# Will this change to a Trainium2 kernel pass its check?

The kernel runs 3 model parts in a row (amd135, samvit, qwen05) on the 8 cores of one Trainium2 chip. It is written with Tile and Bass and kept as a source tree under src/, which a build step joins into one file. The check builds it, runs it in the instruction-level simulator with the race detector on, and compares the outputs with a reference. The source before the change passes.

## The change

~~~diff
--- a/src/amd135/attend.py
+++ b/src/amd135/attend.py
@@ -31,8 +31,7 @@
     todo = chunks(k)
     done = attention.finished(k, todo, [k.sb.mask_half])
     with k.tc.tile_critical(name=f"amd{layer}_attend", done=done):
-        for piece in loads:
-            stream.issue(k, piece, done)
+        stream.refill(k, loads, done)
         attention.pe(k, todo, ORDER)
         attention.act(k, todo)
         attention.dve(k, todo)
--- a/src/amd135/config.py
+++ b/src/amd135/config.py
@@ -1,8 +1,8 @@
 WIDTH = 768
 PIECES = 4
 EPS = 1e-6
-GAIN_A = (0, 12)
-GAIN_M = (6, 18)
+GAIN_A = (0, 6)
+GAIN_M = (12, 18)
 ORDER = [step for steps in (
     "s0 s1 s2 s3 s4 r0 s5 k0 k1 m0 k2 m1 k3 m2 s6 m3 s7 r1 k4 k5 s8 m4 k6 m5 k7 m6 s9 k8 m7 k9 m8 s10 k10 m9 k11 m10 s11 m11 "
     "r2 k12 k13 m12 k14 m13 k15 m14 k16 m15 k17 m16 k18 m17 k19 m18 m19",
--- a/src/amd135/feed.py
+++ b/src/amd135/feed.py
@@ -50,11 +50,6 @@
     for i, bank in enumerate(DOWN):
         nc.vector.wait_ge(s.down_done, 2 * (PIECES - 1) + i + 1)
         outproj.residual(k, bank, i, s.summed_f, sb.xb, not last)
-def sp(k, loads, done):
-    for piece, signal, count in loads:
-        if signal is not None:
-            k.nc.sync.wait_ge(signal, count)
-        stream.issue(k, piece, done)
 def run(k, layer, w, loads, last):
     s, sb, bank = k.s, k.sb, k.whole
     st, gain = sb.stats_m, sb.gains[:, GAIN_M[layer] : GAIN_M[layer] + 6]
@@ -80,5 +75,5 @@
         act(k, st)
         norm.scale(k, st, WIDTH, EPS, True)
         dve(k, st, gain, last)
-        sp(k, loads, done)
+        stream.refill(k, loads, done)
 
--- a/src/amd135/heads.py
+++ b/src/amd135/heads.py
@@ -9,8 +9,7 @@
     done[(s.operand, 2)] += [sb.gains[:], sb.minus_half[:]]
     done |= {(s.squared, 1): [], (s.scaled, 1): [], (s.pool_step, 1): [], (s.flipped, 2): []}
     with k.tc.tile_critical(name=f"amd{layer}_heads", done=done):
-        for piece in loads:
-            stream.issue(k, piece, done)
+        stream.refill(k, loads, done)
         for i in range(2):
             norm.flip_blocks(k, sb.xb, i, 6 + i)
         norm.square(k, sb.x[:], sb.xn[:, 0:768], st)
--- a/src/common/arena.py
+++ b/src/common/arena.py
@@ -39,7 +39,8 @@
     "mask_half": ([128, 320], BF),
     "cos": ([128, 2, 32], BF),
     "sin": ([128, 2, 32], BF),
-    "gains_raw": ([64, 128], BF),
+    "gains_raw": ([24, 128], BF),
+    "gains_late": ([38, 128], BF),
     "gains": ([128, 64], F32),
     "rows": ([65, 2560], BF),
     "qwen_rows": ([1, 1152], BF),
--- a/src/common/consts.py
+++ b/src/common/consts.py
@@ -24,15 +24,14 @@
     nc.gpsimd.dma_start(out=sb.mask_half[:], in_=half_d[bass.ds(k.odd, 1), :, :].rearrange("o p f -> (o p) f"))
     nc.vector.memset(sb.ones[:], 1.0)
     nc.vector.memset(sb.minus_half[:], -0.5)
-def load_gains(k, vectors):
+def load_gains(k, raw, queue, vectors):
+    for src, at in vectors:
+        n = src.size() // 128
+        flat = src if len(src.shape) == 1 else src.flatten()
+        queue.dma_start(out=raw[at : at + n, :], in_=flat.rearrange("(n p) -> n p", p=128))
+def gains_to_columns(k, raw, n, first, bank):
     nc, sb = k.nc, k.sb
-    nc.vector.memset(sb.gains_raw[:], 0.0)
-    for src, at in vectors:
-        n = src.shape[0] // 128
-        nc.scalar.dma_start(out=sb.gains_raw[at : at + n, :], in_=src.rearrange("(n p) -> n p", p=128))
-def gains_to_columns(k):
-    nc, sb = k.nc, k.sb
-    ps = k.banks[5][:, 0:32].bitcast(BF)
-    nc.tensor.transpose(ps, sb.gains_raw[:], sb.ident[0:64, 0:64])
-    nc.vector.tensor_copy(sb.gains[:], ps)
+    ps = k.banks[bank][:, 0 : n // 2].bitcast(BF)
+    nc.tensor.transpose(ps, raw[0:n, :], sb.ident[0:n, 0:n])
+    nc.vector.tensor_copy(sb.gains[:, first : first + n], ps)
 
--- a/src/common/exchange.py
+++ b/src/common/exchange.py
@@ -3,9 +3,9 @@
 SLOTS = 5
 def open_exchange(k, shared, sems):
     return k.tc.collective(replica_groups=GROUP, shared_outs=[t[:] for t in shared], sems=sems)
-def open_attention(k):
+def open_attention(k, more=()):
     sb = k.sb
-    return open_exchange(k, [sb.keys, sb.queries, sb.vals, sb.mixF, sb.mixH], SLOTS)
+    return open_exchange(k, [sb.keys, sb.queries, sb.vals, sb.mixF, sb.mixH, *more], SLOTS + len(more))
 def send(cc, slot, out, src, pattern, acquire, repeat=False):
     how = {"repeat": pattern} if repeat else {"rearrange": pattern}
     inc = cc.remote_dma_broadcast_einops(out, src, remote_sem=cc.sems[slot], **how)
--- a/src/common/stream.py
+++ b/src/common/stream.py
@@ -17,14 +17,16 @@
         (lambda t: t[0:64, 0:4, :], heads[:, :, 0, :]), (lambda t: t[64:128, 0:4, :], heads[:, :, 2, :]),
         (lambda t: t[0:64, 4:6, :], heads[:, 0:4:2, 1, :]), (lambda t: t[64:128, 4:6, :], heads[:, 1:4:2, 1, :]),
     ]
-def start(k, name, pieces):
+def start(k, name, loads):
     done = {}
     with k.tc.tile_critical(name=name, done=done):
-        for piece in pieces:
-            issue(k, piece, done)
-def issue(k, piece, done):
-    sem = k.s.ring[piece.place]
-    for out, src in piece.loads:
-        k.nc.sync.dma_start(out=out, in_=src).then_inc(sem, 16)
-    done[(sem, 16 * len(piece.loads))] = [piece[:]]
+        refill(k, loads, done)
+def refill(k, loads, done):
+    for piece, signal, count in loads:
+        if signal is not None:
+            k.nc.sync.wait_ge(signal, count)
+        sem = k.s.ring[piece.place]
+        for out, src in piece.loads:
+            k.nc.sync.dma_start(out=out, in_=src).then_inc(sem, 16)
+        done[(sem, 16 * len(piece.loads))] = [piece[:]]
 
--- a/src/samvit/attend.py
+++ b/src/samvit/attend.py
@@ -27,8 +27,7 @@
     todo = chunks(k)
     done = attention.finished(k, todo, [k.sb.pos_full, k.sb.pos_half])
     with k.tc.tile_critical(name="sam_attend", done=done):
-        for piece in loads:
-            stream.issue(k, piece, done)
+        stream.refill(k, loads, done)
         attention.pe(k, todo, ORDER)
         attention.act(k, todo)
         attention.dve(k, todo)
--- a/src/samvit/feed.py
+++ b/src/samvit/feed.py
@@ -54,7 +54,7 @@
     for i, bank in enumerate(DOWN):
         nc.vector.wait_ge(s.down_done, 2 * (PIECES - 1) + i + 1)
         outproj.residual(k, bank, i, s.summed_f, sb.xb, False)
-def run(k, w):
+def run(k, w, loads):
     s, sb, bank = k.s, k.sb, k.whole
     st = sb.stats_m
     gain, bias = (sb.gains[:, c : c + 6] for c in (GAIN_M, BIAS_M))
@@ -75,6 +75,7 @@
         (s.summed_f, 2): [sb.x[:], sb.xb[:], bank[6], bank[7]],
     }
     with k.tc.tile_critical(name="sam_feed", done=done):
+        stream.refill(k, loads, done)
         pe(k, w)
         act(k)
         norm.deviation_scale(k, st, EPS)
--- a/src/samvit/heads.py
+++ b/src/samvit/heads.py
@@ -11,8 +11,7 @@
     done[(s.turned, 4)] += [sb.x[:]]
     done |= {(s.aggregated, 2): [], (s.squared, 1): [], (s.scaled, 1): [], (s.pool_step, 1): [], (s.centered, 2): [sb.xb[:]], (s.flipped, 2): []}
     with k.tc.tile_critical(name="sam_heads", done=done):
-        for piece in loads:
-            stream.issue(k, piece, done)
+        stream.refill(k, loads, done)
         norm.moments(k, sb.xb, st)
         norm.deviation_scale(k, st, EPS)
         norm.center(k, sb.xb, xn, st)
--- a/src/schedule.py
+++ b/src/schedule.py
@@ -18,73 +18,83 @@
 from src.qwen05 import load as qwen_load
 from src.qwen05.plan import open_plan
 IN_ORDER = {mybir.EngineType.PE, mybir.EngineType.Activation, mybir.EngineType.SP, mybir.EngineType.Pool}
-def gains(ins):
-    out = []
-    for layer in range(2):
-        out.append((ins["amd135_g_a"][layer, :], amd_config.GAIN_A[layer]))
-        out.append((ins["amd135_g_m"][layer, :], amd_config.GAIN_M[layer]))
-    for name, at in (("g_a", sam_config.GAIN_A), ("b_a", sam_config.BIAS_A), ("g_m", sam_config.GAIN_M), ("b_m", sam_config.BIAS_M)):
-        out.append((ins[f"samvit_{name}"][:], at))
-    out.append((ins["qwen05_g_a"][:], qwen.GAIN_A))
-    out.append((ins["qwen05_g_m"][:], qwen.GAIN_M))
-    return out
-def load_input(k):
+def gains_late(ins):
+    sam = [(ins[f"samvit_{n}"][:], at - 24) for n, at in (("g_a", sam_config.GAIN_A), ("b_a", sam_config.BIAS_A), ("g_m", sam_config.GAIN_M), ("b_m", sam_config.BIAS_M))]
+    return sam + [(ins["qwen05_g_a"][:], qwen.GAIN_A - 24), (ins["qwen05_g_m"][:], qwen.GAIN_M - 24)]
+def prologue(k):
     nc, sb, ins = k.nc, k.sb, k.ins
     nc.scalar.dma_start(out=sb.xb[:], in_=ins["amd135_x"][:, :])
-    consts.load_gains(k, gains(ins))
+    consts.load_gains(k, sb.gains_raw, nc.scalar, [(ins["amd135_g_a"][:, :], 0), (ins["amd135_g_m"][:, :], 12)])
     consts.load_tables(k)
     nc.scalar.dma_start(out=sb.cos[:, 0, :], in_=ins["amd135_cos"][:, :])
     nc.scalar.dma_start(out=sb.sin[:, 1, :], in_=ins["amd135_sin"][:, :])
     nc.vector.tensor_copy(sb.x[:], sb.xb[:])
-    consts.gains_to_columns(k)
+    attention.prepare(k)
+    consts.gains_to_columns(k, sb.gains_raw, 24, 0, 5)
     nc.vector.tensor_copy(sb.cos[:, 1, :], sb.cos[:, 0, :])
     nc.vector.tensor_scalar(sb.sin[:, 0, :], sb.sin[:, 1, :], -1.0, None, OP.mult)
-    attention.prepare(k)
-def store_block(k, out):
-    with exchange.open_exchange(k, [k.sb.gather], 1) as cc:
-        exchange.gather_rows(k, cc, 0, k.sb.xb[:])
+def later_tables(k):
+    consts.load_gains(k, k.sb.gains_late, k.nc.gpsimd, gains_late(k.ins))
+    sam_loads.bias_rows(k)
+    sam_loads.position_biases(k)
+    qwen_load.small_tables(k)
+def store(k, out):
     k.nc.sync.dma_start(out=out[:, :].rearrange("(r p) f -> p r f", r=8), in_=k.sb.gather[:])
-def transformer(k, heads, attend, feed):
-    with exchange.open_attention(k) as cc:
+def transformer(k, heads, attend, feed, shared=(), beside=None, between=None):
+    with exchange.open_attention(k, shared) as cc:
         heads()
         exchange.send_heads(k, cc)
+        if beside:
+            beside(cc)
         attend()
         exchange.send_full_mix(k, cc)
         exchange.send_half_mix(k, cc)
+    if between:
+        between()
     feed()
 def run(tc, ins, outs):
     nc = tc.nc
     arena = open_arena(nc)
     k = SimpleNamespace(tc=tc, nc=nc, ins=ins, outs=outs, arena=arena, sb=arena.sb, banks=arena.banks, whole=arena.whole, s=open_signals(tc))
     a0, a1, w = amd_loads.pieces(k, 0), amd_loads.pieces(k, 1), sam_loads.pieces(k)
+    s = k.s
+    def now(w, *places):
+        return [(w[p], None, 0) for p in places]
+    def heard(w, *places):
+        first, *rest = places
+        return [(w[first], s.scored, 1)] + now(w, *rest)
+    def joined(w, *places):
+        first, *rest = places
+        return [(w[first], s.joined, 2)] + now(w, *rest)
     with tc.manual_schedule(engines=IN_ORDER):
         k.pid = nc.gpsimd.partition_id()
         k.odd = k.pid % 2
-        load_input(k)
-        sam_loads.bias_rows(k)
-        sam_loads.position_biases(k)
-        qwen_load.small_tables(k)
-        s = k.s
-        mlp = list(range(4, 16))
-        def refill(n):
-            out = [(n["o"], s.joined, 2)]
-            for i in range(4):
-                out += [(n[4 + 3 * i], s.gate_done, i + 1), (n[5 + 3 * i], s.up_done, i + 1), (n[6 + 3 * i], s.down_done, 2 * i + 2)]
-            return out
-        stream.start(k, "stream", [a0[p] for p in "kqvo"])
-        transformer(k, lambda: amd_heads.run(k, 0, a0, []),
-                    lambda: amd_attend.run(k, 0, [a0[p] for p in mlp]),
-                    lambda: amd_feed.run(k, 0, a0, [(a1[p], None, 0) for p in "kqv"] + refill(a1), False))
-        transformer(k, lambda: amd_heads.run(k, 1, a1, []),
-                    lambda: amd_attend.run(k, 1, [w[p] for p in "kqv"]),
-                    lambda: amd_feed.run(k, 1, a1, refill(w), True))
-        store_block(k, outs[0])
-        transformer(k, lambda: sam_heads.run(k, w, []), lambda: sam_attend.run(k, []), lambda: sam_feed.run(k, w))
+        prologue(k)
+        stream.start(k, "stream", now(a0, *"kqvo"))
+        transformer(
+            k, lambda: amd_heads.run(k, 0, a0, []),
+            lambda: amd_attend.run(k, 0, heard(a0, *range(4, 12))),
+            lambda: amd_feed.run(k, 0, a0, joined(a0, 12, 13, 14, 15) + now(a1, *"kqvo"), False),
+            beside=lambda cc: later_tables(k), between=lambda: consts.gains_to_columns(k, k.sb.gains_late, 38, 24, 5),
+        )
+        transformer(
+            k, lambda: amd_heads.run(k, 1, a1, now(a1, 4, 5)),
+            lambda: amd_attend.run(k, 1, heard(a1, *range(6, 12))),
+            lambda: amd_feed.run(k, 1, a1, joined(a1, 12, 13, 14, 15) + now(w, *"kqvo"), True),
+        )
+        transformer(
+            k, lambda: sam_heads.run(k, w, now(w, 4, 5)),
+            lambda: sam_attend.run(k, heard(w, 6, 7, 8, 9)),
+            lambda: sam_feed.run(k, w, joined(w, *range(10, 16))),
+            shared=[k.sb.gather], beside=lambda cc: exchange.gather_rows(k, cc, exchange.SLOTS, k.sb.xb[:]), between=lambda: store(k, outs[0]),
+        )
     q = open_plan(k)
     qwen_load.weights(k, q)
     qwen.cache_transposes(k, q)
     qwen.share_input(k, q)
-    store_block(k, outs[1])
+    with exchange.open_exchange(k, [k.sb.gather], 1) as cc:
+        exchange.gather_rows(k, cc, 0, k.sb.xb[:])
+    store(k, outs[1])
     qwen.qkv(k, q)
     qwen.own_tokens(k, q)
     qwen.attention(k, q)
~~~

## Review

The diff removes sp from src/amd135/feed.py and now queues four own-layer pieces behind a wait on s.joined inside that block. Starting from that hunk: which pieces does this feed read, and which semaphores does it wait on?

~~~text
$ cat -n src/amd135/feed.py | sed -n '1,80p'
1	from src.common import mlp, norm, outproj, stream
2	from src.common.mlp import DOWN, EXPAND
3	from src.amd135.config import EPS, GAIN_M, PIECES, WIDTH
4	def pe(k, w):
5	    s, sb = k.s, k.sb
6	    outproj.flip_full(k)
7	    outproj.join(k, w["o"], (0, 1, 2, 3))
8	    outproj.flip_half(k)
9	    outproj.join(k, w["o"], (4, 5), None)
10	    for i in range(2):
11	        k.nc.tensor.wait_ge(s.summed, i + 1)
12	        norm.flip_blocks(k, sb.xn, i, 2 + i)
13	    def both(n):
14	        for i, signal in enumerate((s.gate_done, s.up_done)):
15	            mlp.expand(k, n, w[4 + 3 * n + i], EXPAND[n % 2][i], signal, n == 0 and i == 0)
16	    both(0)
17	    both(1)
18	    mlp.flip_hid(k, 0)
19	    both(2)
20	    mlp.contract(k, 0, w[6], False)
21	    mlp.flip_hid(k, 1)
22	    both(3)
23	    mlp.flip_hid(k, 2)
24	    mlp.contract(k, 1, w[9], False)
25	    mlp.contract(k, 2, w[12], False)
26	    mlp.flip_hid(k, 3)
27	    mlp.contract(k, 3, w[15], True)
28	def act(k, st):
29	    nc, s, sb = k.nc, k.s, k.sb
30	    outproj.mix_operand(k, nc.scalar.copy, nc.scalar.wait_ge, 0)
31	    outproj.mix_operand(k, nc.scalar.copy, nc.scalar.wait_ge, 1)
32	    nc.scalar.wait_ge(s.summed, 2)
33	    norm.square(k, sb.x[:], sb.hid[:].rearrange("p a f -> p (a f)")[:, 0:768], st)
34	    nc.scalar.wait_ge(s.scaled, 1)
35	    for n in range(PIECES):
36	        mlp.bend_gate(k, n, st[:, 3:4])
37	        if n:
38	            mlp.hid_out(k, n - 1)
39	    mlp.hid_out(k, PIECES - 1)
40	def dve(k, st, gain, last):
41	    nc, s, sb = k.nc, k.s, k.sb
42	    for i in range(2):
43	        nc.vector.wait_ge(s.joined, i + 1)
44	        outproj.residual(k, i, i, s.summed, sb.xn)
45	    for i in range(2):
46	        norm.gain_blocks(k, sb.hT2, gain, i, 2 + i)
47	    nc.vector.wait_ge(s.scaled, 1)
48	    for n in range(PIECES):
49	        mlp.gate_times_up(k, n, st[:, 4:5])
50	    for i, bank in enumerate(DOWN):
51	        nc.vector.wait_ge(s.down_done, 2 * (PIECES - 1) + i + 1)
52	        outproj.residual(k, bank, i, s.summed_f, sb.xb, not last)
53	def sp(k, loads, done):
54	    for piece, signal, count in loads:
55	        if signal is not None:
56	            k.nc.sync.wait_ge(signal, count)
57	        stream.issue(k, piece, done)
58	def run(k, layer, w, loads, last):
59	    s, sb, bank = k.s, k.sb, k.whole
60	    st, gain = sb.stats_m, sb.gains[:, GAIN_M[layer] : GAIN_M[layer] + 6]
61	    done = {
62	        (s.mix_flipped, 2): [sb.mixF[:], sb.mixH[:]],
63	        (s.mix_ready, 2): [],
64	        (s.joined, 2): [sb.mixT[:], w["o"][:]],
65	        (s.summed, 2): [],
66	        (s.squared, 1): [], (s.scaled, 1): [sb.minus_half[:]], (s.pool_step, 3): [],
67	        (s.flipped, 2): [sb.xn[:]],
68	        (s.operand, 2): [sb.gains[:]],
69	        (s.gate_done, PIECES): [w[4 + 3 * n][:] for n in range(PIECES)],
70	        (s.up_done, PIECES): [w[5 + 3 * n][:] for n in range(PIECES)] + [sb.hT2[:]],
71	        (s.bent, PIECES): [], (s.bent_twice, PIECES): [],
72	        (s.hid_done, PIECES): [sb.gated[:], st[:], bank[0], bank[2]],
73	        (s.hid_flipped, PIECES): [sb.hid[:], sb.tables[:]],
74	        (s.hid_ready, PIECES): [bank[4], bank[5]],
75	        (s.down_done, 2 * PIECES): [w[6 + 3 * n][:] for n in range(PIECES)] + [sb.hidT[:]],
76	        (s.summed_f, 2): [sb.x[:], sb.xb[:], bank[6], bank[7]],
77	    }
78	    with k.tc.tile_critical(name=f"amd{layer}_feed", done=done):
79	        pe(k, w)
80	        act(k, st)
~~~

Feed's pe reads w[12] through w[15] at lines 15, 25 and 27 without any wait on a ring semaphore in lines 4-27; the expand and contract helpers remain to be read. The diff loads those pieces inside this block. What do stream.py's pieces, places and ring signals look like?

~~~text
$ cat -n src/common/stream.py | sed -n '1,40p'
1	from src.common.arena import ring_piece
2	UNITS = (0, 3, 6, 9) + tuple(range(12, 36, 2))
3	class Piece:
4	    def __init__(self, k, name, place, shape, loads, unit=None):
5	        self.tensor = ring_piece(k.nc, k.arena, name, UNITS[place] if unit is None else unit, shape)
6	        self.place = place
7	        self.loads = [(cut(self.tensor), src) for cut, src in loads]
8	    def __getitem__(self, index):
9	        return self.tensor[index]
10	def rows_of(src):
11	    return src.rearrange("(b p) n -> p b n", p=128)
12	def whole(t):
13	    return t[:]
14	def head_rows(src):
15	    heads = src.rearrange("(j t e) n -> e j t n", j=4, t=3)
16	    return [
17	        (lambda t: t[0:64, 0:4, :], heads[:, :, 0, :]), (lambda t: t[64:128, 0:4, :], heads[:, :, 2, :]),
18	        (lambda t: t[0:64, 4:6, :], heads[:, 0:4:2, 1, :]), (lambda t: t[64:128, 4:6, :], heads[:, 1:4:2, 1, :]),
19	    ]
20	def start(k, name, pieces):
21	    done = {}
22	    with k.tc.tile_critical(name=name, done=done):
23	        for piece in pieces:
24	            issue(k, piece, done)
25	def issue(k, piece, done):
26	    sem = k.s.ring[piece.place]
27	    for out, src in piece.loads:
28	        k.nc.sync.dma_start(out=out, in_=src).then_inc(sem, 16)
29	    done[(sem, 16 * len(piece.loads))] = [piece[:]]
~~~

The same feed lines call expand and contract from the module mlp, which the first import of src/amd135/feed.py places in src/common. Do those helpers wait on the ring semaphore of the piece they are handed, or on other signals only?

~~~text
$ cat -n src/common/mlp.py | sed -n '1,60p'
1	from src.common.kinds import ACT, BF, OP
2	EXPAND, FLIP, DOWN = ((0, 1), (2, 3)), (4, 5), (6, 7)
3	def expand(k, n, w, bank, signal, first_waits, row=None):
4	    nc, sb, s = k.nc, k.sb, k.s
5	    if n >= 2:
6	        nc.tensor.wait_ge(s.hid_done, n - 1)
7	    for b in range(6):
8	        if first_waits and b in (0, 3):
9	            nc.tensor.wait_ge(s.operand, 1 + b // 3)
10	        last = nc.tensor.matmul(k.banks[bank], lhsT=sb.hT2[:, b, :], rhs=w[:, b, :], start=b == 0, stop=b == 5 and row is None)
11	    if row is not None:
12	        p, c = row
13	        last = nc.tensor.matmul(k.banks[bank], lhsT=sb.ones[p : p + 1, :], rhs=sb.rows[p : p + 1, c : c + 512], start=False, stop=True)
14	    last.then_inc(signal, 1)
15	def flip_hid(k, n):
16	    nc, sb, s = k.nc, k.sb, k.s
17	    nc.tensor.wait_ge(s.hid_done, n + 1)
18	    if n >= 2:
19	        nc.tensor.wait_ge(s.hid_ready, n - 1)
20	    ps = k.banks[FLIP[n % 2]][:, 0:256].bitcast(BF)
21	    for b in range(4):
22	        last = nc.tensor.transpose(ps[:, b * 128 : b * 128 + 128], sb.hid[:, n % 2, b * 128 : b * 128 + 128], sb.ident)
23	    last.then_inc(s.hid_flipped, 1)
24	def contract(k, n, w, last_piece, row=None):
25	    nc, sb, s = k.nc, k.sb, k.s
26	    nc.tensor.wait_ge(s.hid_ready, n + 1)
27	    for i, bank in enumerate(DOWN):
28	        c = slice(i * 384, i * 384 + 384)
29	        for b in range(4):
30	            last = nc.tensor.matmul(
31	                k.banks[bank][:, 0:384], lhsT=sb.hidT[:, n % 3, b, :], rhs=w[:, b, c],
32	                start=n == 0 and b == 0, stop=last_piece and b == 3 and row is None,
33	            )
34	        if last_piece and row is not None:
35	            p, at = row
36	            last = nc.tensor.matmul(k.banks[bank][:, 0:384], lhsT=sb.ones[p : p + 1, :], rhs=sb.rows[p : p + 1, at + c.start : at + c.stop], start=False, stop=True)
37	        last.then_inc(s.down_done, 1)
38	def bend_gate(k, n, half_scale):
39	    nc, sb, s = k.nc, k.sb, k.s
40	    nc.scalar.wait_ge(s.gate_done, n + 1)
41	    if n >= 2:
42	        nc.scalar.wait_ge(s.hid_done, n - 1)
43	    nc.scalar.activation(sb.gated[:, n % 2, :], k.banks[EXPAND[n % 2][0]], ACT.Tanh, scale=half_scale).then_inc(s.bent, 1)
44	def hid_out(k, n):
45	    nc, sb, s = k.nc, k.sb, k.s
46	    nc.scalar.wait_ge(s.hid_flipped, n + 1)
47	    ps = k.banks[FLIP[n % 2]][:, 0:256].bitcast(BF)
48	    nc.scalar.copy(sb.hidT[:, n % 3].rearrange("p b t -> p (b t)"), ps).then_inc(s.hid_ready, 1)
49	def gate_times_up(k, n, half_square):
50	    nc, sb, s = k.nc, k.sb, k.s
51	    g, u = (k.banks[b] for b in EXPAND[n % 2])
52	    t = sb.gated[:, n % 2, :]
53	    nc.vector.wait_ge(s.bent, n + 1)
54	    nc.vector.scalar_tensor_tensor(t, t, 1.0, g, OP.add, OP.mult).then_inc(s.bent_twice, 1)
55	    nc.vector.wait_ge(s.bent_twice, n + 1)
56	    nc.vector.wait_ge(s.up_done, n + 1)
57	    if n >= 2:
58	        nc.vector.wait_ge(s.hid_flipped, n - 1)
59	    nc.vector.scalar_tensor_tensor(sb.hid[:, n % 2, :], t, half_square, u, OP.mult, OP.mult).then_inc(s.hid_done, 1)
~~~

The lines showed no ring wait: expand waits on hid_done and operand, contract on hid_ready. Open hazards: feed pieces read before landing; the scored and joined counts on SP; xb under the gather; bank 5 and the gains rows; arena space; SP blocking. Which library lines define tile_critical and its done argument?

~~~text
$ grep -rnE 'tile_critical|_critical\b|wait_critical' lib/concourse
(library or docs, not printed)
~~~

The search pointed to lib/concourse/tile_rust.pyi, whose line 849 defines tile_critical, with line 847 for the data waits beside it. Do those lines show whether the library adds any wait for a transfer and a reader that stand inside one section?

~~~text
$ cat -n lib/concourse/tile_rust.pyi | sed -n '843,920p'
(library or docs, not printed)
~~~

Those stub lines gave only the signature, so they did not show whether a transfer and a reader inside one section get an automatic wait. The pages in docs may state it. Which page lines describe tile_critical, its done argument, and what orders instructions within the body?

~~~text
$ grep -rnE 'tile_critical|done=' docs
(library or docs, not printed)
~~~

The search pointed to docs/trainium-docs/programming-models/02-tile.md, lines 118 to 160, and its line 118 says that a section's body is raw and gets no waits between its own instructions. How do done keys order later sections, and what does the page say of accesses within the section?

~~~text
$ cat -n docs/trainium-docs/programming-models/02-tile.md | sed -n '116,168p'
(library or docs, not printed)
~~~

Lines 118 and 153 answer: with done=, Tile orders the body's instructions behind earlier work that touched their tensors, but puts no wait between two instructions of the body, so feed's transfers of w[12] to w[15] need a kernel wait. The diff also queues ten through fifteen in src/samvit/feed.py. Is stream imported there, and does its pe wait for landing?

~~~text
$ cat -n src/samvit/feed.py | sed -n '1,60p'
1	from src.common import mlp, norm, outproj, stream
2	from src.common.kinds import ACT, BF
3	from src.common.mlp import DOWN, EXPAND, FLIP
4	from src.samvit.config import BIAS_M, EPS, GAIN_M, PIECES, ROW_UP, ROWS
5	def pe(k, w):
6	    s, sb = k.s, k.sb
7	    outproj.flip_full(k)
8	    outproj.join(k, w["o"], (0, 1, 2, 3))
9	    outproj.flip_half(k)
10	    outproj.join(k, w["o"], (4, 5), ROWS["o"])
11	    for i in range(2):
12	        k.nc.tensor.wait_ge(s.centered, i + 1)
13	        norm.flip_blocks(k, sb.xn, i, 2 + i)
14	    def up(n):
15	        mlp.expand(k, n, w[4 + 2 * n], EXPAND[n % 2][0], s.up_done, n == 0, ROW_UP[n])
16	    def down(n):
17	        mlp.contract(k, n, w[5 + 2 * n], n == PIECES - 1, ROWS["down"])
18	    up(0)
19	    up(1)
20	    for n in range(3):
21	        mlp.flip_hid(k, n)
22	        up(n + 2)
23	        down(n)
24	    mlp.flip_hid(k, 3)
25	    up(5)
26	    mlp.flip_hid(k, 4)
27	    down(3)
28	    down(4)
29	    mlp.flip_hid(k, 5)
30	    down(5)
31	def act(k):
32	    nc, s, sb = k.nc, k.s, k.sb
33	    outproj.mix_operand(k, nc.scalar.copy, nc.scalar.wait_ge, 0)
34	    outproj.mix_operand(k, nc.scalar.copy, nc.scalar.wait_ge, 1)
35	    for n in range(PIECES):
36	        nc.scalar.wait_ge(s.up_done, n + 1)
37	        if n >= 2:
38	            nc.scalar.wait_ge(s.hid_flipped, n - 1)
39	        nc.scalar.activation(sb.hid[:, n % 2, :], k.banks[EXPAND[n % 2][0]], ACT.Gelu_apprx_tanh).then_inc(s.hid_done, 1)
40	def dve(k, st, gain, bias):
41	    nc, s, sb = k.nc, k.s, k.sb
42	    for i in range(2):
43	        nc.vector.wait_ge(s.joined, i + 1)
44	        outproj.residual(k, i, i, s.summed)
45	    nc.vector.wait_ge(s.summed, 2)
46	    norm.moments(k, sb.x, st)
47	    norm.center(k, sb.x, sb.xn, st)
48	    for i in range(2):
49	        norm.gain_bias_blocks(k, sb.hT2, gain, bias, i, 2 + i)
50	    for n in range(PIECES):
51	        nc.vector.wait_ge(s.hid_flipped, n + 1)
52	        ps = k.banks[FLIP[n % 2]][:, 0:256].bitcast(BF)
53	        nc.vector.tensor_copy(sb.hidT[:, n % 3].rearrange("p b t -> p (b t)"), ps).then_inc(s.hid_ready, 1)
54	    for i, bank in enumerate(DOWN):
55	        nc.vector.wait_ge(s.down_done, 2 * (PIECES - 1) + i + 1)
56	        outproj.residual(k, bank, i, s.summed_f, sb.xb, False)
57	def run(k, w):
58	    s, sb, bank = k.s, k.sb, k.whole
59	    st = sb.stats_m
60	    gain, bias = (sb.gains[:, c : c + 6] for c in (GAIN_M, BIAS_M))
~~~

stream is imported at line 1, and pe lines 5-30 of src/samvit/feed.py hold no ring wait, though up(3) to down(5) read pieces ten to fifteen. The called helpers could still wait. Across src, where do ring, scored and joined occur, and does any line make an engine wait on ring?

~~~text
$ grep -rnE '\bring\b|\bscored\b|s\.joined|wait_ge\(sem|lower_ap|synchronizes' src
src/samvit/feed.py:43:        nc.vector.wait_ge(s.joined, i + 1)
src/samvit/feed.py:64:        (s.joined, 2): [sb.mixT[:], w["o"][:]],
src/schedule.py:70:            out = [(n["o"], s.joined, 2)]
src/common/stream.py:26:    sem = k.s.ring[piece.place]
src/common/signals.py:5:    "scored maxed rowed row_copied spread raised mixed inverted normed cleared "
src/common/signals.py:12:    s.ring = [tc.alloc_semaphore(f"ring{i}") for i in range(RING)]
src/common/outproj.py:35:            last.then_inc(s.joined, 1)
src/common/attention.py:23:    last.then_inc(s.scored, 1)
src/common/attention.py:26:    nc.vector.wait_ge(s.scored, i + 1)
src/common/attention.py:125:        (s.scored, 12): [],
src/amd135/feed.py:43:        nc.vector.wait_ge(s.joined, i + 1)
src/amd135/feed.py:64:        (s.joined, 2): [sb.mixT[:], w["o"][:]],
~~~

The list answers: ring occurs in src only at stream.py:26 and signals.py:12, and no listed wait names it; scored and joined rise at attention.py:23 and outproj.py:35. The feed hazard thus stands open in both feeds. Which docs lines say how the simulator reports racing or unwritten SBUF reads?

~~~text
$ grep -rnE 'race detector|race_detect|detect_race|uninitiali[sz]ed|unwritten|[Rr]aces? (is|are) (found|reported)' docs
(library or docs, not printed)
~~~

Next is the exchange hunk. In src/common/exchange.py, what orders gather_rows, its slot and its readers?

~~~text
$ cat -n src/common/exchange.py | sed -n '1,60p'
1	from src.common.kinds import CORES
2	GROUP = [list(range(CORES))]
3	SLOTS = 5
4	def open_exchange(k, shared, sems):
5	    return k.tc.collective(replica_groups=GROUP, shared_outs=[t[:] for t in shared], sems=sems)
6	def open_attention(k):
7	    sb = k.sb
8	    return open_exchange(k, [sb.keys, sb.queries, sb.vals, sb.mixF, sb.mixH], SLOTS)
9	def send(cc, slot, out, src, pattern, acquire, repeat=False):
10	    how = {"repeat": pattern} if repeat else {"rearrange": pattern}
11	    inc = cc.remote_dma_broadcast_einops(out, src, remote_sem=cc.sems[slot], **how)
12	    cc.wait_inc(cc.sems[slot], inc, acquire=[acquire])
13	def send_heads(k, cc):
14	    sb = k.sb
15	    keys = "p r s f -> p r (s f)"
16	    send(cc, 0, sb.keys[0:64].rearrange(keys), sb.send_k[:].rearrange(keys), "R p S f -> S p R f", sb.keys[:])
17	    send(cc, 1, sb.queries[0:64], sb.send_q[:], "R p S f -> S p R f", sb.queries[:])
18	    send(cc, 2, sb.vals[:], sb.send_v[:], "R p S f -> S p R f", sb.vals[:])
19	def send_full_mix(k, cc):
20	    send(cc, 3, k.sb.mixF[:], k.sb.mix_full[:], "R p S f -> S p R f", k.sb.mixF[:])
21	def send_half_mix(k, cc):
22	    send(cc, 4, k.sb.mixH[:], k.sb.mix_half[:], "R p S f -> S p R f", k.sb.mixH[:])
23	def gather_rows(k, cc, slot, src):
24	    send(cc, slot, k.sb.gather[:], src, "R p f -> S p R f", k.sb.gather[:], repeat=True)
~~~

The feed race is still the open hazard, and the arena hunk adds gains_late to the fixed SBUF layout. In src/common/arena.py, where are the named tiles placed, and which limit could the added row push over?

~~~text
$ cat -n src/common/arena.py | sed -n '1,80p'
1	from types import SimpleNamespace
2	from src.common.kinds import BF, BYTES, F32, U8
3	UNIT = 3072
4	RING_UNITS = 36
5	FIXED = UNIT * RING_UNITS
6	RESIDENT = {
7	    "x": ([128, 768], F32),
8	    "xb": ([128, 768], BF),
9	    "xn": ([128, 896], BF),
10	    "hT": ([128, 6, 128], BF),
11	    "raw": ([128, 4, 384], BF),
12	    "turn_a": ([128, 2, 384], BF),
13	    "turn_b": ([128, 2, 384], BF),
14	    "turned": ([128, 4, 384], BF),
15	    "send_k": ([64, 8, 2, 128], BF),
16	    "send_q": ([64, 8, 192], BF),
17	    "send_v": ([128, 8, 130], BF),
18	    "keys": ([128, 8, 2, 128], BF),
19	    "queries": ([128, 8, 192], BF),
20	    "vals": ([128, 8, 130], BF),
21	    "probs": ([128, 8, 512], BF),
22	    "inverse": ([128, 12], F32),
23	    "mix_full": ([128, 8, 64], BF),
24	    "mix_half": ([64, 8, 64], BF),
25	    "mixF": ([128, 8, 64], BF),
26	    "mixH": ([64, 8, 64], BF),
27	    "mixT": ([128, 6, 128], BF),
28	    "hT2": ([128, 6, 128], BF),
29	    "gated": ([128, 2, 512], F32),
30	    "hid": ([128, 2, 512], BF),
31	    "hidT": ([128, 3, 4, 128], BF),
32	    "stats_a": ([128, 16], F32),
33	    "stats_m": ([128, 16], F32),
34	    "stats_q": ([64, 16], F32),
35	    "minus_half": ([128, 1], F32),
36	    "negmax": ([128, 12], BF),
37	    "tables": ([128, 4, 128], BF),
38	    "ones": ([128, 128], BF),
39	    "mask_half": ([128, 320], BF),
40	    "cos": ([128, 2, 32], BF),
41	    "sin": ([128, 2, 32], BF),
42	    "gains_raw": ([64, 128], BF),
43	    "gains": ([128, 64], F32),
44	    "rows": ([65, 2560], BF),
45	    "qwen_rows": ([1, 1152], BF),
46	    "qwen_cos": ([16, 2, 32], BF),
47	    "qwen_sin": ([16, 2, 32], BF),
48	    "own_cols": ([16, 2], BF),
49	    "own_rows": ([2, 16], BF),
50	    "sum_cores": ([128, 16], BF),
51	    "pos_full": ([128, 2, 256], BF),
52	    "pos_half": ([128, 256], BF),
53	    "gather": ([128, 8, 768], BF),
54	    "cacheT": ([128, 2, 2048], BF),
55	}
56	def size_of(shape, kind):
57	    size = BYTES[kind]
58	    for n in shape[1:]:
59	        size *= n
60	    return (size + 31) // 32 * 32
61	def open_arena(nc):
62	    base = (nc.sbuf_base + 31) // 32 * 32
63	    total = nc.sbuf_usable_end // 32 * 32 - base
64	    nc.alloc_sbuf_tensor("arena", [128, total], U8)
65	    put, start = SimpleNamespace(), {}
66	    at = FIXED
67	    for name, (shape, kind) in RESIDENT.items():
68	        start[name] = at
69	        setattr(put, name, nc.alloc_sbuf_tensor_at(name, shape, kind, offset=base + at))
70	        at += size_of(shape, kind)
71	    assert at <= total, (at, total)
72	    for i, name in enumerate(("ident", "flip", "mask_q", "mask_k")):
73	        setattr(put, name, put.tables[:, i, :])
74	    twos = [nc.alloc_psum_tensor(f"banks{i}{i + 1}", [128, 1024], F32) for i in (0, 2)]
75	    ones = [nc.alloc_psum_tensor(f"bank{i}", [128, 512], F32) for i in range(4, 8)]
76	    banks = [t[:, c : c + 512] for t in twos for c in (0, 512)] + [t[:] for t in ones]
77	    whole = [t[:] for t in twos for _ in range(2)] + [t[:] for t in ones]
78	    return SimpleNamespace(base=base, total=total, start=start, sb=put, banks=banks, whole=whole)
79	def ring_piece(nc, arena, name, unit, shape, kind=BF):
80	    assert unit * UNIT + size_of(shape, kind) <= FIXED, name
~~~

The exchange lines show that each send calls wait_inc on its own slot with its destination in acquire=, and the arena lines show a placement assert at line 71, whose limit was not read. Neither closes the feed hazard, which the ring search leaves unguarded. Does the check on the changed kernel report it as a data race?

## Verdict

1. The change moves amd135 pieces 12 to 15 from the attend section, or the previous feed, into the feed section that uses them, behind joined 2 on SP. It moves samvit pieces 10 to 15 likewise.
2. Before, transfer and matmul stood in different sections, and with done= Tile orders the later body's readers behind the earlier transfer of a listed piece (02-tile.md:153).
3. Now they share one section, and Tile puts no wait between two instructions of one body (02-tile.md:118). PE reads w[12] to w[15] at src/amd135/feed.py:15, 25 and 27. expand waits on hid_done and operand, and contract on hid_ready (mlp.py:6, 9, 26). The search for ring over src gives signals.py:12 and stream.py:26, neither a wait. samvit/feed.py:14-30 has the same gap.
4. joined orders PE's o matmuls before the SP transfers; it does not order the transfers' completion before the later reads. The listed ring key speaks to later sections.
5. Open: the scored count within attend, xb under the longer gather, bank 5, the gains rows and SP blocking. Each exchange send names its own slot and, in acquire=, its destination (exchange.py:11-12). The arena gains one tile, gains_late, of 256 bytes (128 BF elements) in each partition; the limit at arena.py:71 was not read.
6. The feed race weighs most. If a transfer lands late, PE could also read unwritten bytes, but the unordered pair likely appears as a data race first.

Forecast: data race.

## The check

~~~text
tile_stack_amd135_samvit_qwen05.py: 27 modules, 1357 lines
E   concourse.bass_interp.WorkerRaceCondition: Worker process crashed during simulation: 1 (exit code 1), 2 (exit code 1), 3 (exit code 1), 4 (exit code 1), 5 (exit code 1), 6 (exit code 1), 7 (exit code 1), 8 (exit code 1)
E   Worker 1 raised bass_rust.RaceCondition: Single-core race (core 0)
E   READ(timed_kernel/amd0_gate3_156) without proper synchronization with prior op WRITE(timed_kernel/amd0_gate3_156) that updates ring13 to 16, but this READ only waited on ring13 >= 0. The prior op is SDMA packets on HWDGE queue of SP (qSPDynamicHW) engines 0,1,2,3,4,5,6,7,8,9,10,11,12,13,14,15 (#16 on engine 0).
E   Prior Instruction I-989 :  SP DMACopy wait:S[scored]>=12 out=[dt.bfloat16@timed_kernel/amd0_gate3_156_set:[[3072, 128], [512, 6], [1, 512]]] in=[dt.bfloat16@amd135_w_gate_set+1536:[[2048, 128], [262144, 6], [1, 512]]] queue=qSPDynamicHW mode=Copy oob_is_err=True cce_op=AluOpType.bypass single_packet=False ant_dge_precooked=True  update:S[ring13]+=16 layer=timed_kernel
E   Current Instruction I-863 :  PE Matmult wait:S[hid_done]>=2 out=[dt.float32@banks23_set:[[1024, 128], [1, 512]]] in=[dt.bfloat16@timed_kernel/amd0_gate3_156_set:[[3072, 128], [1, 512]], dt.bfloat16@timed_kernel/hT2_115_set:[[768, 128], [1, 128]]] start_tensor_calc=True stop_tensor_calc=False tile_size=(128, 128) tile_position=(0, 0)  layer=timed_kernel
E   Prior WRITE AP: PhysicalAccessPattern(ap=[[3072, 128], [512, 6], [1, 512]], offset=0, dtype=dt.bfloat16, dynamic_ap_info=None, memref='timed_kernel/amd0_gate3_156', memsetref='timed_kernel/amd0_gate3_156_set', shape_register=None, bass_ap=None)
E   Current READ AP: PhysicalAccessPattern(ap=[[3072, 128], [1, 512]], offset=0, dtype=dt.bfloat16, dynamic_ap_info=None, memref='timed_kernel/amd0_gate3_156', memsetref='timed_kernel/amd0_gate3_156_set', shape_register=None, bass_ap=None)
E   Shadow view of prior WRITE:626
E   Shadow view of current READ:690
E   Prior Instruction Traceback:
E     File "test_sim_stack_amd135_samvit_qwen05.py", line 1161, in test_tile_stack_amd135_samvit_qwen05
E       _rtest()
E     File "test_sim_stack_amd135_samvit_qwen05.py", line 867, in test_tile_stack_amd135_samvit_qwen05
E       _ret = tile_stack_amd135_samvit_qwen05_kernel(tc, ins, outs)
E     File "src/main.py:16, in tile_stack_amd135_samvit_qwen05_kernel
E       schedule__run(tc, ins, outs)
E     File "src/schedule.py:74, in schedule__run
E       schedule__transformer(
E     File "src/schedule.py:54, in schedule__transformer
E       feed()
E     File "src/schedule.py:77, in <lambda>
E       lambda: amd135_feed__run(k, 0, a0, joined(a0, 12, 13, 14, 15) + now(a1, *"kqvo"), False),
E     File "src/amd135/feed.py:78, in amd135_feed__run
E       common_stream__refill(k, loads, done)
E     File "src/common/stream.py:30, in common_stream__refill
E       k.nc.sync.dma_start(out=out, in_=src).then_inc(sem, 16)
E   Current Instruction Traceback:
E     File "test_sim_stack_amd135_samvit_qwen05.py", line 1161, in test_tile_stack_amd135_samvit_qwen05
E       _rtest()
E     File "test_sim_stack_amd135_samvit_qwen05.py", line 867, in test_tile_stack_amd135_samvit_qwen05
E       _ret = tile_stack_amd135_samvit_qwen05_kernel(tc, ins, outs)
E     File "src/main.py:16, in tile_stack_amd135_samvit_qwen05_kernel
E       schedule__run(tc, ins, outs)
E     File "src/schedule.py:74, in schedule__run
E       schedule__transformer(
E     File "src/schedule.py:54, in schedule__transformer
E       feed()
E     File "src/schedule.py:77, in <lambda>
E       lambda: amd135_feed__run(k, 0, a0, joined(a0, 12, 13, 14, 15) + now(a1, *"kqvo"), False),
E     File "src/amd135/feed.py:74, in amd135_feed__run
...
E     File "src/common/mlp.py:10, in common_mlp__expand
E       last = nc.tensor.matmul(k.banks[bank], lhsT=sb.hT2[:, b, :], rhs=w[:, b, :], start=b == 0, stop=b == 5 and row is None)
E   caused by RuntimeError: in instruction I-863: OpDebugInfo(OpDebugInfoData { op_name: None, tensorizer_id: None, filename: Some("tile_stack_amd135_samvit_qwen05.py"), lineno: Some(479), bass_funcname: Some("common_mlp__expand"), kernel_name: Some("test_tile_stack_amd135_samvit_qwen05:timed_kernel"), 
E   (The other workers' errors are in this exception's `raised`, and on stderr.)
1 failed
~~~

## Finding the cause

The check answered data race: a PE matmul in expand read amd0_gate3 with only ring13 >= 0 against the SP transfer that raises ring13 by 16. A wait on that signal inside the section is the likely cure. Which rules from line 168 on of 02-tile.md bind such a wait on a listed semaphore?

~~~text
$ cat -n docs/trainium-docs/programming-models/02-tile.md | sed -n '166,200p'
(library or docs, not printed)
~~~

Item 2 at line 169 leaves transfers and matmuls of one body to the kernel, and item 1 asks the body to add exactly the largest value listed for a semaphore. The wait to try is at that value. Where are Piece objects built in src, and how many loads do the moved pieces carry?

~~~text
$ grep -rnE 'Piece\(|whole, |whole\)|def pieces|head_rows' src
src/samvit/loads.py:3:from src.common.stream import Piece, head_rows, rows_of, whole
src/samvit/loads.py:5:def pieces(k):
src/samvit/loads.py:8:        w[n] = Piece(k, f"sam_{n}", i, [128, 6, 768], [(whole, rows_of(ins[f"samvit_w_{n}"][:, :]))])
src/samvit/loads.py:9:    w["o"] = Piece(k, "sam_o", 3, [128, 6, 768], head_rows(ins["samvit_w_o"][:, :]))
src/samvit/loads.py:12:        w[4 + 2 * n] = Piece(k, f"sam_up{n}", 4 + 2 * n, [128, 6, 512], [(whole, rows_of(ins["samvit_w_up"][:, c]))])
src/samvit/loads.py:13:        w[5 + 2 * n] = Piece(k, f"sam_down{n}", 5 + 2 * n, [128, 4, 768], [(whole, rows_of(ins["samvit_w_down"][c, :]))])
src/schedule.py:58:    k = SimpleNamespace(tc=tc, nc=nc, ins=ins, outs=outs, arena=arena, sb=arena.sb, banks=arena.banks, whole=arena.whole, s=open_signals(tc))
src/common/arena.py:79:    return SimpleNamespace(base=base, total=total, start=start, sb=put, banks=banks, whole=whole)
src/common/stream.py:14:def head_rows(src):
src/amd135/loads.py:1:from src.common.stream import Piece, head_rows, rows_of, whole
src/amd135/loads.py:3:def pieces(k, layer):
src/amd135/loads.py:6:        w[n] = Piece(k, f"amd{layer}_{n}", i, [128, 6, 768], [(whole, rows_of(ins[f"amd135_w_{n}"][layer, :, :]))])
src/amd135/loads.py:7:    w["o"] = Piece(k, f"amd{layer}_o", 3, [128, 6, 768], head_rows(ins["amd135_w_o"][layer, :, :]))
src/amd135/loads.py:11:            w[4 + 3 * n + i] = Piece(k, f"amd{layer}_{name}{n}", 4 + 3 * n + i, [128, 6, 512], [(whole, rows_of(ins[f"amd135_w_{name}"][layer, :, c]))])
src/amd135/loads.py:12:        w[6 + 3 * n] = Piece(k, f"amd{layer}_down{n}", 6 + 3 * n, [128, 4, 768], [(whole, rows_of(ins["amd135_w_down"][layer, c, :]))])
~~~

The patch would put a wait beside expand and contract in samvit's pe as well, where the diff loads ten to fifteen in the section. Reading around the run hunk of src/samvit/feed.py: which of its done keys and lines stand in the changed tree?

~~~text
$ cat -n src/samvit/feed.py | sed -n '57,90p'
57	def run(k, w, loads):
58	    s, sb, bank = k.s, k.sb, k.whole
59	    st = sb.stats_m
60	    gain, bias = (sb.gains[:, c : c + 6] for c in (GAIN_M, BIAS_M))
61	    done = {
62	        (s.mix_flipped, 2): [sb.mixF[:], sb.mixH[:]],
63	        (s.mix_ready, 2): [],
64	        (s.joined, 2): [sb.mixT[:], w["o"][:]],
65	        (s.summed, 2): [],
66	        (s.aggregated, 2): [], (s.squared, 1): [], (s.scaled, 1): [sb.minus_half[:]], (s.pool_step, 1): [],
67	        (s.centered, 2): [st[:]],
68	        (s.flipped, 2): [sb.xn[:]],
69	        (s.operand, 2): [sb.gains[:]],
70	        (s.up_done, PIECES): [w[4 + 2 * n][:] for n in range(PIECES)] + [sb.hT2[:]],
71	        (s.hid_done, PIECES): [bank[0], bank[2]],
72	        (s.hid_flipped, PIECES): [sb.hid[:], sb.tables[:]],
73	        (s.hid_ready, PIECES): [bank[4], bank[5]],
74	        (s.down_done, 2 * PIECES): [w[5 + 2 * n][:] for n in range(PIECES)] + [sb.hidT[:], sb.rows[:], sb.ones[:]],
75	        (s.summed_f, 2): [sb.x[:], sb.xb[:], bank[6], bank[7]],
76	    }
77	    with k.tc.tile_critical(name="sam_feed", done=done):
78	        stream.refill(k, loads, done)
79	        pe(k, w)
80	        act(k)
81	        norm.deviation_scale(k, st, EPS)
82	        dve(k, st, gain, bias)
~~~

The search answers: pieces ten to fifteen of samvit and twelve to fifteen of amd135 carry one load each, so each raises its ring signal by 16, and lines 57-82 show the samvit section in place. The patch adds the matching waits. Do these waits clear the race, and does another error stand behind it?

The message names PE reading amd0_gate3 at mlp.py:10 with ring13 >= 0, while the SP transfer of stream.py:30 raises ring13 to 16. The change's line joined(a0, 12, 13, 14, 15) in src/schedule.py puts that transfer in the feed section whose pe multiplies the piece. Before, the pieces were loaded in an earlier section, and with done= Tile ordered the reader behind the transfer of a listed piece. Between two instructions of one body Tile puts no wait (02-tile.md:118). joined holds back the transfer but does not report its arrival; expand waits on hid_done, contract on hid_ready. samvit pieces 10 to 15 have the same gap through stream.refill in sam_feed. The patch lets PE wait on the ring signal at 16 times the piece's loads before each such use.

~~~diff
--- a/src/amd135/feed.py
+++ b/src/amd135/feed.py
@@ -12,6 +12,8 @@
         norm.flip_blocks(k, sb.xn, i, 2 + i)
     def both(n):
         for i, signal in enumerate((s.gate_done, s.up_done)):
+            if n == 3:
+                stream.landed(k, w[4 + 3 * n + i])
             mlp.expand(k, n, w[4 + 3 * n + i], EXPAND[n % 2][i], signal, n == 0 and i == 0)
     both(0)
     both(1)
@@ -22,8 +24,10 @@
     both(3)
     mlp.flip_hid(k, 2)
     mlp.contract(k, 1, w[9], False)
+    stream.landed(k, w[12])
     mlp.contract(k, 2, w[12], False)
     mlp.flip_hid(k, 3)
+    stream.landed(k, w[15])
     mlp.contract(k, 3, w[15], True)
 def act(k, st):
     nc, s, sb = k.nc, k.s, k.sb
--- a/src/common/stream.py
+++ b/src/common/stream.py
@@ -21,6 +21,8 @@
     done = {}
     with k.tc.tile_critical(name=name, done=done):
         refill(k, loads, done)
+def landed(k, piece):
+    k.nc.tensor.wait_ge(k.s.ring[piece.place], 16 * len(piece.loads))
 def refill(k, loads, done):
     for piece, signal, count in loads:
         if signal is not None:
--- a/src/samvit/feed.py
+++ b/src/samvit/feed.py
@@ -12,8 +12,12 @@
         k.nc.tensor.wait_ge(s.centered, i + 1)
         norm.flip_blocks(k, sb.xn, i, 2 + i)
     def up(n):
+        if n >= 3:
+            stream.landed(k, w[4 + 2 * n])
         mlp.expand(k, n, w[4 + 2 * n], EXPAND[n % 2][0], s.up_done, n == 0, ROW_UP[n])
     def down(n):
+        if n >= 3:
+            stream.landed(k, w[5 + 2 * n])
         mlp.contract(k, n, w[5 + 2 * n], n == PIECES - 1, ROWS["down"])
     up(0)
     up(1)
~~~

The race on ring13 should be cured in both feeds, and the kernel likely passes. SP's transfers wait on joined, which PE raises ahead of its new waits, so no cycle is expected. Bank 5, the gains rows and the xb gather remain less closely read, and one of them could still surface.

~~~text
tile_stack_amd135_samvit_qwen05.py: 27 modules, 1367 lines
Relative error of output 0 in the simulator: 6.249e-03
Relative error of output 1 in the simulator: 7.863e-03
Relative error of output 2 in the simulator: 8.676e-03
1 passed
~~~

The fix was run again with one part left out at a time (lines of the changed kernel):
- src/amd135/feed.py:15: needed; without it: E   concourse.bass_interp.WorkerRaceCondition: Worker process crashed during simulation: 1 (exit code 1), 2 (exit code 1), 3 (exit code 1), 4 (exit code 1), 5 (exit code 1), 6 (exit code 1), 7 (exit c
- src/amd135/feed.py:25: not needed, the check passes without it.
- src/amd135/feed.py:27: needed; without it: E   concourse.bass_interp.WorkerRaceCondition: Worker process crashed during simulation: 1 (exit code 1), 2 (exit code 1), 3 (exit code 1), 4 (exit code 1), 5 (exit code 1), 6 (exit code 1), 7 (exit c
- src/common/stream.py:24: needed; without it: 
- src/samvit/feed.py:15: needed; without it: E   concourse.bass_interp.WorkerRaceCondition: Worker process crashed during simulation: 1 (exit code 1), 2 (exit code 1), 3 (exit code 1), 4 (exit code 1), 5 (exit code 1), 6 (exit code 1), 7 (exit c
- src/samvit/feed.py:17: needed; without it: E   concourse.bass_interp.WorkerRaceCondition: Worker process crashed during simulation: 1 (exit code 1), 2 (exit code 1), 3 (exit code 1), 4 (exit code 1), 5 (exit code 1), 6 (exit code 1), 7 (exit c

What is left of the fix, which passes:

~~~diff
--- a/src/amd135/feed.py
+++ b/src/amd135/feed.py
@@ -12,6 +12,8 @@
         norm.flip_blocks(k, sb.xn, i, 2 + i)
     def both(n):
         for i, signal in enumerate((s.gate_done, s.up_done)):
+            if n == 3:
+                stream.landed(k, w[4 + 3 * n + i])
             mlp.expand(k, n, w[4 + 3 * n + i], EXPAND[n % 2][i], signal, n == 0 and i == 0)
     both(0)
     both(1)
@@ -24,6 +26,7 @@
     mlp.contract(k, 1, w[9], False)
     mlp.contract(k, 2, w[12], False)
     mlp.flip_hid(k, 3)
+    stream.landed(k, w[15])
     mlp.contract(k, 3, w[15], True)
 def act(k, st):
     nc, s, sb = k.nc, k.s, k.sb
--- a/src/common/stream.py
+++ b/src/common/stream.py
@@ -21,6 +21,8 @@
     done = {}
     with k.tc.tile_critical(name=name, done=done):
         refill(k, loads, done)
+def landed(k, piece):
+    k.nc.tensor.wait_ge(k.s.ring[piece.place], 16 * len(piece.loads))
 def refill(k, loads, done):
     for piece, signal, count in loads:
         if signal is not None:
--- a/src/samvit/feed.py
+++ b/src/samvit/feed.py
@@ -12,8 +12,12 @@
         k.nc.tensor.wait_ge(s.centered, i + 1)
         norm.flip_blocks(k, sb.xn, i, 2 + i)
     def up(n):
+        if n >= 3:
+            stream.landed(k, w[4 + 2 * n])
         mlp.expand(k, n, w[4 + 2 * n], EXPAND[n % 2][0], s.up_done, n == 0, ROW_UP[n])
     def down(n):
+        if n >= 3:
+            stream.landed(k, w[5 + 2 * n])
         mlp.contract(k, n, w[5 + 2 * n], n == PIECES - 1, ROWS["down"])
     up(0)
     up(1)
~~~

## Why

The change moves the transfers of amd135 pieces 12-15 and samvit pieces 10-15 into the feed sections whose PE matmuls read them. By 02-tile.md, Tile adds no waits between the instructions of one tile_critical body. The first run reported a race: PE read amd0_gate3 with only ring13 >= 0 against the SP transfer raising ring13 to 16. With PE waits on ring the kernel passed; omitting those for amd135 pieces 13 and 14, or 15, or for samvit's up or down pieces brought WorkerRaceCondition back. The wait for amd135 piece 12 proved unnecessary; the runs do not isolate why.

In these versions the kernel passed without ring waits when these pieces were loaded in an earlier section; loaded in the reading section, it raced without ring waits and passed with them on all but amd135 piece 12.

Read before the verdict: src/amd135/feed.py:1-80, src/common/stream.py:1-40, src/common/mlp.py:1-60, lib/concourse/tile_rust.pyi:843-920, docs/trainium-docs/programming-models/02-tile.md:116-168, src/samvit/feed.py:1-60, src/common/exchange.py:1-60, src/common/arena.py:1-80.
